# Will this change to a Trainium2 kernel pass its check?

The kernel runs 3 model parts in a row (gte, moonl, ernie) on the 8 cores of one Trainium2 chip. It is written with Tile and Bass and kept as a source tree under src/, which a build step joins into one file. The check builds it, runs it in the instruction-level simulator with the race detector on, and compares the outputs with a reference. The source before the change passes.

## The change

~~~diff
--- a/src/schedule.py
+++ b/src/schedule.py
@@ -29,13 +29,12 @@
 from src.moonl import rows as m_rows
 def loads(k):
     s, gate = k.s, stream.gate
-    values = e_loads.values(k)
-    items = g_loads.own(k) + g_loads.up_w(k) + g_loads.down_w(k) + m_loads.queries(k)
-    items += [gate(s.s_mix, 2 * SENT)] + m_loads.latent(k)
-    items += [gate(s.s_x1, 3 * SENT)] + m_loads.out_w(k) + m_loads.gate_up_w(k)
-    items += [gate(s.s_part, 3 * SENT), gate(s.dn, 4)] + e_loads.keys(k)
-    items += [gate(s.s_lat, 4 * SENT)] + m_loads.down_w(k) + e_loads.small(k) + e_loads.gate_w(k)
-    items += [gate(s.s_mmix, SENT)] + values
+    items = g_loads.own(k) + g_loads.up_w(k) + g_loads.down_w(k) + m_loads.queries(k) + m_loads.latent(k)
+    items += [gate(s.s_mix, 2 * SENT)] + m_loads.out_w(k)
+    items += [gate(s.s_x1, 3 * SENT)] + m_loads.gate_up_w(k) + m_loads.down_w(k)
+    items += [gate(s.s_part, 3 * SENT), gate(s.dn, 4)] + e_loads.keys(k) + e_loads.gate_w(k)
+    items += [gate(s.s_lat, 4 * SENT)] + e_loads.small(k)
+    items += [gate(s.vp, 4)] + e_loads.values(k)
     items += [gate(s.s_h2, 3 * SENT)] + e_loads.queries(k)
     items += [gate(s.kev_a, 8), gate(s.kev_d, 9)] + e_loads.out_w(k)
     items += [gate(s.s_mpart, 3 * SENT), gate(s.s_y, SENT)] + e_loads.up_w(k)
@@ -78,7 +77,7 @@
     m_rows.pool(k)
     e_oproj.pool(k)
     e_mlp.pool(k)
-    for sem, sends in ((s.s_mpart, 3), (s.s_y, 1), (s.sent, 7)):
+    for sem, sends in ((s.s_mmix, 1), (s.s_mpart, 3), (s.s_y, 1), (s.sent, 7)):
         nc.gpsimd.wait_ge(sem, sends * SENT)
 def pe(k):
     k.pid_pe = k.nc.tensor.partition_id()
~~~

## Review

The change reorders the load list in loads(k) and adds a wait on s_mmix to the pool engine. How is the load list consumed, and what do the sync and pool engines do in order?

~~~text
$ cat -n src/schedule.py | sed -n '1,80p'
1	from types import SimpleNamespace
2	from src.common import arena, attention, consts, params, sems, stream
3	from src.common import exchange, warm
4	from src.common.exchange import FIRST_GOT, SENT
5	from src.ernie import attn as e_attn
6	from src.ernie import keys as e_keys
7	from src.ernie import loads as e_loads
8	from src.ernie import mlp as e_mlp
9	from src.ernie import oproj as e_oproj
10	from src.ernie import plan as e_plan
11	from src.ernie import qkv as e_qkv
12	from src.gte import attn as g_attn
13	from src.gte import loads as g_loads
14	from src.gte import mlp as g_mlp
15	from src.gte import oproj as g_oproj
16	from src.gte import plan as g_plan
17	from src.gte import qkv as g_qkv
18	from src.gte import rows as g_rows
19	from src.gte import turn as g_turn
20	from src.moonl import attn as m_attn
21	from src.moonl import inp as m_inp
22	from src.moonl import lift as m_lift
23	from src.moonl import loads as m_loads
24	from src.moonl import mlp as m_mlp
25	from src.moonl import oproj as m_oproj
26	from src.moonl import plan as m_plan
27	from src.moonl import proj as m_proj
28	from src.moonl import reorder as m_reorder
29	from src.moonl import rows as m_rows
30	def loads(k):
31	    s, gate = k.s, stream.gate
32	    values = e_loads.values(k)
33	    items = g_loads.own(k) + g_loads.up_w(k) + g_loads.down_w(k) + m_loads.queries(k)
34	    items += [gate(s.s_mix, 2 * SENT)] + m_loads.latent(k)
35	    items += [gate(s.s_x1, 3 * SENT)] + m_loads.out_w(k) + m_loads.gate_up_w(k)
36	    items += [gate(s.s_part, 3 * SENT), gate(s.dn, 4)] + e_loads.keys(k)
37	    items += [gate(s.s_lat, 4 * SENT)] + m_loads.down_w(k) + e_loads.small(k) + e_loads.gate_w(k)
38	    items += [gate(s.s_mmix, SENT)] + values
39	    items += [gate(s.s_h2, 3 * SENT)] + e_loads.queries(k)
40	    items += [gate(s.kev_a, 8), gate(s.kev_d, 9)] + e_loads.out_w(k)
41	    items += [gate(s.s_mpart, 3 * SENT), gate(s.s_y, SENT)] + e_loads.up_w(k)
42	    return items
43	def sp(k):
44	    nc, s = k.nc, k.s
45	    first = g_loads.inputs(k) + g_loads.out_w(k) + g_loads.gate_w(k)
46	    stream.issue(k, first, window=sems.RING)
47	    k.pid = nc.sync.partition_id()
48	    rest = loads(k)
49	    k.at = stream.places(first + rest)
50	    stream.issue(k, rest, len(first))
51	    for arrived, n, done in ((s.l0, 2, s.done0), (s.l1, 4, s.done1)):
52	        nc.sync.wait_ge(s.rw, n)
53	        nc.sync.wait_ge(arrived, FIRST_GOT)
54	        nc.sync.nop().then_inc(done, 1)
55	def pool(k):
56	    nc, s = k.nc, k.s
57	    consts.pool(k)
58	    g_qkv.pool_fill(k)
59	    g_qkv.pool(k, k.g.wkh, k.g.wk, "wk")
60	    g_turn.pool(k)
61	    g_qkv.pool(k, k.g.wqh, k.g.wq, "wq")
62	    exchange.hello(k)
63	    consts.pool_loads(k)
64	    attention.pool(k, k.ga)
65	    g_attn.pool(k)
66	    g_oproj.pool(k)
67	    m_reorder.pool(k)
68	    g_mlp.pool(k)
69	    m_inp.pool(k)
70	    m_proj.pool(k)
71	    m_lift.pool(k)
72	    g_rows.pool(k)
73	    attention.pool(k, k.ma)
74	    e_mlp.clear(k)
75	    m_attn.pool(k)
76	    m_oproj.pool(k)
77	    m_mlp.pool(k)
78	    m_rows.pool(k)
79	    e_oproj.pool(k)
80	    e_mlp.pool(k)
~~~

What order do the remaining engines follow?

~~~text
$ cat -n src/schedule.py | sed -n '81,160p'
81	    for sem, sends in ((s.s_mpart, 3), (s.s_y, 1), (s.sent, 7)):
82	        nc.gpsimd.wait_ge(sem, sends * SENT)
83	def pe(k):
84	    k.pid_pe = k.nc.tensor.partition_id()
85	    k.nc.tensor.wait_ge(k.s.ones, 1)
86	    warm.keep(k, 6, 7)
87	    g_turn.pe(k, (0, 1, 2))
88	    g_turn.pe_biases(k)
89	    g_qkv.pe(k, 0)
90	    g_turn.pe(k, (3, 4))
91	    g_turn.pe_tables(k)
92	    g_qkv.pe(k, 1)
93	    g_qkv.pe(k, 2)
94	    g_qkv.pe_values(k)
95	    g_attn.pe(k, k.ga)
96	    g_turn.pe_own(k)
97	    params.pe(k)
98	    g_oproj.pe(k)
99	    g_mlp.pe(k)
100	    m_inp.pe(k)
101	    m_proj.pe(k)
102	    g_rows.pe(k)
103	    e_keys.pe(k)
104	    m_lift.pe(k)
105	    m_attn.pe(k, k.ma)
106	    m_oproj.pe(k)
107	    m_mlp.pe(k)
108	    m_rows.pe(k)
109	    e_qkv.pe(k)
110	    e_attn.pe(k)
111	    e_oproj.pe(k)
112	    e_mlp.pe(k)
113	    e_mlp.finish_pe(k)
114	def act(k):
115	    consts.act_loads(k)
116	    k.nc.scalar.preload_act_table_set("natural_log_exp_and_others")
117	    g_turn.act(k)
118	    g_qkv.act(k)
119	    attention.act(k, k.ga)
120	    g_turn.act_own(k)
121	    g_oproj.act(k)
122	    g_mlp.act(k)
123	    m_inp.act(k)
124	    m_proj.act(k)
125	    e_keys.act(k)
126	    m_lift.act(k)
127	    attention.act(k, k.ma)
128	    m_oproj.act(k)
129	    m_mlp.act(k)
130	    m_rows.act(k)
131	    e_qkv.act(k)
132	    e_attn.act(k)
133	    e_oproj.act(k)
134	    e_mlp.act(k)
135	    e_mlp.finish_act(k)
136	def dve(k):
137	    k.pid_dve = k.nc.vector.partition_id()
138	    g_turn.dve(k)
139	    g_qkv.dve(k)
140	    attention.dve(k, k.ga)
141	    params.dve(k)
142	    g_oproj.dve(k)
143	    g_mlp.dve(k)
144	    m_inp.dve(k)
145	    m_proj.dve(k)
146	    g_rows.dve(k)
147	    e_keys.dve(k)
148	    m_lift.dve(k)
149	    attention.dve(k, k.ma)
150	    m_oproj.dve(k)
151	    m_mlp.dve(k)
152	    m_rows.dve(k)
153	    e_qkv.dve(k)
154	    m_rows.dve_land(k)
155	    e_attn.dve(k)
156	    e_oproj.dve(k)
157	    e_mlp.dve(k)
158	    e_mlp.finish_dve(k)
159	def run(tc, ins, outs):
160	    nc = tc.nc
~~~

The schedule imports the three plans. Where are ernie's tiles placed?

~~~text
$ cat -n src/ernie/plan.py | sed -n '1,21p'
1	from src.common.arena import END, KB, W0, W1, W2, W3, stack
2	from src.common.isa import BF, F32, P
3	from src.moonl import plan as moonl
4	LATER = moonl.KEEP["latA"][0]
5	KEEP = {**stack(LATER, LATER + 2 * KB, ("h2R", (24, 1024), BF)), **stack(LATER + 2 * KB, LATER + 5 * KB, ("parts", (P, 8, 192), BF)), **stack(LATER + 5 * KB, LATER + 6 * KB, ("x2A", (P, 8, 24), F32))}
6	KEYS = stack(W0, W1, ("kc", (P, 6, 11, 128), BF), ("ewg", (P, 8, 384), BF))
7	CACHE = stack(W3, W3 + 34 * KB, ("kT", (P, 66, 128), BF), ("vc", (P, 6, 11, 128), BF))
8	PROJ = stack(W3 + 34 * KB, END, ("ewq", (P, 8, 1024), BF))
9	SMALL = stack(W2 + 22 * KB + 512, W3, ("ewk", (P, 8, 128), BF), ("ewv", (P, 8, 128), BF), ("ewd", (P, 3, 1024), BF))
10	OUT = stack(W0, W0 + 17 * KB, ("ewo", (P, 8, 1024), BF))
11	MLP = stack(W2, W3, ("ewu", (P, 8, 384), BF))
12	PARTNER = stack(moonl.BASE, moonl.ACT["x2"][0], ("x6", (P, 2, 8, 3), BF), ("xoR", (P, 8, 3), F32))
13	ACTS = stack(
14	    moonl.ACT["x2"][0], moonl.ACT["mact"][0],
15	    ("esq", (P, 2, 8, 3), BF), ("exg", (P, 2, 8, 3), F32), ("ers", (P, 6), F32), ("eh6", (P, 2, 8, 3), BF), ("qk", (P, 10, 6), F32), ("et", (P, 9, 6), F32), ("eq6", (P, 9, 6), BF),
16	    ("m1", (P, 48), F32), ("m2", (P, 48), F32), ("m3", (48, 1), F32), ("dg", (48, 48), BF), ("pT", (P, 11, 48), BF), ("pn", (P, 48), F32), ("pvn", (P, 48), F32), ("tot", (P, 48), F32),
17	    ("emix", (P, 48), BF), ("xoS", (P, 8, 3), F32), ("ex2", (P, 8, 3), F32), ("esq2", (P, 8, 3), BF), ("exg2", (P, 8, 3), F32), ("ers2", (P, 3), F32), ("eh2", (P, 8, 3), BF), ("h2A", (P, 8, 24), BF),
18	    ("eact", (P, 72), F32), ("ehid", (P, 3, 24), BF), ("epart", (P, 192), BF), ("yT", (P, 8, 24), BF),
19	)
20	ROWS = {**stack(moonl.ACT["mhid"][0], moonl.ACT["mpart"][0], ("erows", (24, 1024), BF)), **stack(moonl.ACT["mact"][0] + 2 * KB, moonl.ACT["mhid"][0], ("hrow", (3, 1024), BF))}
21	PLAN = {**KEEP, **KEYS, **CACHE, **PROJ, **SMALL, **OUT, **MLP, **PARTNER, **ACTS, **ROWS}
~~~

Where are moonl's tiles placed?

~~~text
$ cat -n src/moonl/plan.py | sed -n '1,23p'
1	from src.common.arena import ACTS, ACTS_END, END, KB, LAND, LAND_END, W1, W2, W3, stack
2	from src.common.isa import BF, F32, P
3	KEEP = stack(LAND + 16 * KB, LAND_END, ("land1", (64, 8, 1024), BF), ("latA", (P, 8, 2, 64), BF), ("krA", (96, 8, 64), BF), ("qA", (96, 8, 128), BF))
4	MLP = {**stack(W1, W2, ("mwd", (P, 6, 1024), BF)), **stack(W2, W3, ("mwg", (P, 8, 704), BF), ("mwu", (P, 8, 704), BF))}
5	OUT = stack(W3 + 34 * KB, END, ("mwo", (P, 8, 1024), BF))
6	IN = stack(W3, W3 + 34 * KB, ("wq9", (P, 9, 12, 128), BF), ("wkv", (P, 8, 288), BF), ("lift", (P, 2, 2, 128), BF), ("tab", (64, 2, 16), BF), ("tab8", (64, 2, 8, 16), BF))
7	BASE = ACTS + 1920 + 960 + 1536
8	ATT = stack(
9	    BASE, ACTS_END,
10	    ("msq", (P, 6, 64), BF), ("mxg", (P, 8, 64), F32), ("mrs", (P, 64), F32), ("h", (P, 8, 64), BF), ("csT", (P, 2, 64), BF), ("qn", (P, 8, 64), BF), ("qr", (P, 2, 2, 64), BF),
11	    ("mt", (P, 4, 2, 64), F32), ("kt", (64, 4, 16), F32), ("ss", (64, 1), F32), ("junk", (64, 256), BF), ("lat", (64, 256), BF), ("kr", (64, 32), BF), ("latT", (P, 2, 64), BF),
12	    ("krT", (96, 64), BF), ("latP", (P, 2, 512), BF), ("mq", (P, 2, 512), BF), ("mk", (P, 2, 512), BF), ("mv", (P, 4, 2, 65), BF), ("mpT", (P, 2, 4, 512), BF),
13	    ("mdiag", (P, 8, 128), BF), ("mmx", (P, 8), F32), ("mrc", (P, 2, 4), F32), ("mix", (P, 4, 128), BF),
14	)
15	ACT = stack(
16	    BASE, ACTS_END,
17	    ("mixR", (64, 8, 128), BF), ("x2", (P, 8, 64), F32), ("xg2", (P, 8, 64), F32), ("rs2", (P, 64), F32), ("h2", (P, 4, 8, 64), BF),
18	    ("mact", (P, 2, 512), F32), ("mhid", (P, 6, 256), BF), ("mpart", (P, 3, 512), BF), ("mrecv", (P, 3, 512), BF), ("y1T", (P, 8, 64), BF),
19	)
20	LATE = {**stack(ACT["xg2"][0], ACT["rs2"][0], ("mu", (P, 512), F32)), **stack(ACT["mact"][0], ACT["mhid"][0], ("mrows", (64, 1024), BF)),
21	        **stack(ACT["mpart"][0], ACT["mrecv"][0], ("sq2", (P, 8, 64), BF)), **stack(ACT["mrecv"][0], ACT["y1T"][0], ("mixT", (P, 8, 64), BF))}
22	ACT_END = ACT["y1T"][0] + 1024
23	PLAN = {**KEEP, **MLP, **OUT, **IN, **ATT, **ACT, **LATE}
~~~

Where are gte's tiles placed?

~~~text
$ cat -n src/gte/plan.py | sed -n '1,23p'
1	from src.common.arena import ACTS, ACTS_END, KB, LAND, W0, W1, W2, W3, stack
2	from src.common.isa import BF, F32, P
3	KEEP = stack(LAND, LAND + 16 * KB, ("land0", (80, 8, 768), BF), ("recv", (40, 8, 192), BF))
4	MLP = stack(W0, W1, ("wg", (P, 6, 768), BF), ("wu", (P, 6, 768), BF), ("wd", (P, 6, 768), BF))
5	WO = stack(W1, W2, ("woA", (P, 4, 768), BF), ("woB", (P, 2, 768), BF))
6	IN = stack(
7	    W2, W3,
8	    ("x", (P, 5, 768), BF), ("cs", (P, 2, 5, 32), BF), ("cs4", (P, 5, 2, 128), BF), ("wq", (P, 6, 192), BF), ("wk", (P, 6, 192), BF), ("wv", (P, 6, 192), BF),
9	    ("wqh", (P, 6, 2, 128), BF), ("wkh", (P, 6, 2, 128), BF), ("bv", (1, 192), BF), ("xT", (P, 6, 640), BF),
10	)
11	ATT = stack(
12	    ACTS, ACTS_END,
13	    ("mix", (P, 3, 192), BF), ("cosT", (P, 640), BF), ("sinT", (P, 640), BF), ("raw", (P, 3, 2, 320), BF), ("q", (P, 2, 320), BF), ("qm", (P, 640), BF), ("kk", (P, 2, 640), BF), ("t", (P, 2, 2, 320), BF),
14	    ("v", (P, 5, 3, 65), BF), ("pT", (P, 2, 5, 384), BF), ("diag", (P, 8, 128), BF), ("mx", (P, 8), F32), ("rc", (P, 2, 3), F32),
15	)
16	OWN = stack(ACTS_END - 3 * KB, ACTS_END, ("xo", (80, 768), BF), ("xoT", (P, 6, 80), BF))
17	ACT = stack(
18	    ACTS + 1920, ACTS_END - 3 * KB,
19	    ("y0T", (P, 6, 80), BF), ("rows", (80, 768), BF), ("zb", (P, 6, 80), BF), ("z", (P, 6, 80), F32), ("c", (P, 6, 80), F32), ("xg", (P, 6, 80), F32), ("sq", (P, 6, 80), BF),
20	    ("rs", (P, 80), F32), ("x1", (P, 6, 80), F32), ("x1T", (P, 4, 6, 80), BF), ("act", (P, 2, 320), F32), ("hid", (P, 6, 320), BF), ("part", (P, 3, 480), BF),
21	    ("psum", (P, 3, 480), BF), ("u", (P, 480), F32), ("mT", (P, 6, 80), BF),
22	)
23	PLAN = {**KEEP, **MLP, **WO, **IN, **ATT, **OWN, **ACT}
~~~

The schedule showed semaphores taken from k.s. Where are the gate semaphores in loads(k), apart from s_mpart and s_y, named in src?

~~~text
$ grep -rnE 's_mix|s_x1|s_part|s_lat\b|s_mmix|\bvp\b|\.dn\b|s_h2|kev_' src
src/gte/mlp.py:37:    dve.wait_ge(s.dn, 4)
src/gte/mlp.py:44:        exchange.to_die(k, [(x, g.psum[:, x - 1], g.part[:, x - 1], arrived)], s.s_part)
src/gte/attn.py:47:        exchange.to_all(k, k.g.recv[24 * part : 24 + 16 * part], k.g.mix[64 * part : 64 * part + 64, 0:x], k.s.xa, k.s.s_mix, "rearrange",
src/gte/qkv.py:42:        last.then_inc(s.vp, 1)
src/gte/qkv.py:53:        act.wait_ge(s.vp, i + 1)
src/gte/oproj.py:54:    exchange.to_die(k, [(x, g.x1T[:, x], g.x1T[:, 0], s.xx1) for x in range(1, 4)], s.s_x1)
src/ernie/attn.py:11:    pe.wait_ge(s.kev_d, 9)
src/ernie/attn.py:12:    pe.wait_ge(s.kev_a, 8)
src/ernie/keys.py:13:            pe.wait_ge(s.kev_a if g % 2 else s.kev_d, g // 2 - 1)
src/ernie/keys.py:23:    take(k, k.nc.scalar, k.nc.scalar.copy, k.s.kev_a, 1)
src/ernie/keys.py:25:    take(k, k.nc.vector, k.nc.vector.tensor_copy, k.s.kev_d, 0)
src/moonl/proj.py:67:    for sem, sends in ((s.s_mix, 2), (s.s_x1, 3), (s.s_part, 3)):
src/moonl/proj.py:70:    exchange.to_all(k, m.krA[64:96], m.krT[64:96, :], s.xk, s.s_lat, "repeat", "R p f -> S p R f")
src/moonl/proj.py:72:    exchange.to_all(k, m.latA[:].rearrange("p r t n -> p r (t n)"), m.latT[:].rearrange("p t n -> p (t n)"), s.xl, s.s_lat, "repeat", "R p f -> S p R f")
src/moonl/proj.py:74:    exchange.to_all(k, m.qA[0:64], m.qn[:], s.xn, s.s_lat, "rearrange", "R (h d) S n -> S d R (h n)", h=2)
src/moonl/proj.py:76:    exchange.to_all(k, m.qA[64:96], m.qr[:].rearrange("p x h n -> p x (h n)"), s.xr, s.s_lat, "rearrange", "R (S d) x c -> S (x d) R c", d=16)
src/moonl/mlp.py:29:    dve.wait_ge(s.dn, 8)
src/moonl/attn.py:46:    k.nc.gpsimd.wait_ge(k.s.s_lat, 4 * SENT)
src/moonl/attn.py:48:    exchange.to_all(k, m.mixR[:], m.mix[:], k.s.xm, k.s.s_mmix, "rearrange", "R (S i) b n -> S (b i) R n", i=16)
src/moonl/lift.py:20:    last.then_inc(s.vp, 1)
src/moonl/lift.py:37:    dve.wait_ge(s.vp, 4)
src/moonl/oproj.py:45:    exchange.to_die(k, [(x, k.m.h2[:, x], k.m.h2[:, 0], k.s.xx2) for x in range(1, 4)], k.s.s_h2)
src/schedule.py:34:    items += [gate(s.s_mix, 2 * SENT)] + m_loads.latent(k)
src/schedule.py:35:    items += [gate(s.s_x1, 3 * SENT)] + m_loads.out_w(k) + m_loads.gate_up_w(k)
src/schedule.py:36:    items += [gate(s.s_part, 3 * SENT), gate(s.dn, 4)] + e_loads.keys(k)
src/schedule.py:37:    items += [gate(s.s_lat, 4 * SENT)] + m_loads.down_w(k) + e_loads.small(k) + e_loads.gate_w(k)
src/schedule.py:38:    items += [gate(s.s_mmix, SENT)] + values
src/schedule.py:39:    items += [gate(s.s_h2, 3 * SENT)] + e_loads.queries(k)
src/schedule.py:40:    items += [gate(s.kev_a, 8), gate(s.kev_d, 9)] + e_loads.out_w(k)
src/common/mlp.py:44:    last.then_inc(s.dn, 1)
src/common/mlp.py:48:        act.wait_ge(s.dn, d0 + x)
src/common/sems.py:5:    "qk", "raw", "rp", "vp", "vv",
src/common/sems.py:10:    "kp", "kev_a", "kev_d", "eq", "er", "erp", "es", "em", "emp", "ew", "ev", "en", "eo", "er2", "er3", "ex", "eg", "eh", "ed", "ef", "ey",
src/common/sems.py:13:    "s_mix", "s_x1", "s_part", "s_lat", "s_mmix", "s_h2", "s_mpart", "s_y",
~~~

The plans place vc at W3+16896, 16896 bytes long, over the tail of wq9, wkv, lift, tab and part of tab8; the old guard was s_mmix, the new one vp at 4. Further hazards: mwd over woA and woB under s_x1, mwo at W3+34 KB under s_mix, latent loads ungated, the s_mmix drain. Which lift matmul raises vp, and what reads lift afterwards?

~~~text
$ cat -n src/moonl/lift.py | sed -n '1,48p'
1	from src.common.exchange import GOT
2	from src.common.stream import landed
3	def blocks(ap):
4	    return ap.rearrange("p (b r i) -> p b r i", b=4, r=8)
5	def from_cores(ap):
6	    return ap.rearrange("p r (b i) -> p b r i", b=4)
7	def pe(k):
8	    pe, m, s = k.nc.tensor, k.m, k.s
9	    landed(k, pe, "mlift")
10	    pe.wait_ge(s.lp, 2)
11	    for h in range(2):
12	        for t in range(2):
13	            last = pe.matmul(k.bank.f32(h, 512, rows=(0, 64)), m.lift[:, t, h, 0:64], m.latP[:, t, :], start=t == 0, stop=t == 1)
14	        last.then_inc(s.kn, 1)
15	    pe.wait_ge(s.qx, 1)
16	    for b in range(4):
17	        for t in range(2):
18	            last = pe.matmul(k.bank.f32(2, 512)[:, 128 * b : 128 * b + 128].rearrange("p (h e) -> p h e", h=2), m.latP[:, t, b * 128 : b * 128 + 128],
19	                             m.lift[:, t, :, 64:128], start=t == 0, stop=t == 1)
20	    last.then_inc(s.vp, 1)
21	def act(k):
22	    act, m, s = k.nc.scalar, k.m, k.s
23	    for h in range(2):
24	        act.wait_ge(s.kn, h + 1)
25	        act.copy(m.mk[0:64, h, :], k.bank.f32(h, 512, rows=(0, 64))).then_inc(s.ke, 1)
26	    act.wait_ge(s.xn, GOT)
27	    act.wait_ge(s.xr, GOT)
28	    act.copy(blocks(m.mq[0:96, 1]), from_cores(m.qA[:, :, 64:128])).then_inc(s.qo_a, 1)
29	def dve(k):
30	    dve, m, s = k.nc.vector, k.m, k.s
31	    dve.wait_ge(s.xl, GOT)
32	    for t in range(2):
33	        dve.tensor_copy(blocks(m.latP[:, t]), from_cores(m.latA[:, :, t])).then_inc(s.lp, 1)
34	    dve.wait_ge(s.xn, GOT)
35	    dve.wait_ge(s.xr, GOT)
36	    dve.tensor_copy(blocks(m.mq[0:96, 0]), from_cores(m.qA[:, :, 0:64])).then_inc(s.qo_d, 1)
37	    dve.wait_ge(s.vp, 4)
38	    dve.tensor_copy(m.mv[:, :, :, 0:64], k.bank.f32(2, 512).rearrange("p (b h e) -> p b h e", b=4, h=2)).then_inc(s.vv, 1)
39	def pool(k):
40	    pool, m, s = k.nc.gpsimd, k.m, k.s
41	    pool.memset(m.mv[:, :, :, 64:65], 1.0).then_inc(s.ones, 1)
42	    pool.wait_ge(s.ones, 3)
43	    for t in (m.mq, m.mk):
44	        pool.memset(t[96:128], 0.0).then_inc(s.ones, 1)
45	    pool.wait_ge(s.ones, 5)
46	    pool.wait_ge(s.xk, GOT)
47	    for h in range(2):
48	        pool.tensor_copy(blocks(m.mk[64:96, h]), from_cores(m.krA[64:96])).then_inc(s.ko, 1)
~~~

The grep showed gte/qkv.py line 42 also incrementing vp, which decides whether 4 can be met before the lift. How many increments does that file make, and what do they follow?

~~~text
$ cat -n src/gte/qkv.py | sed -n '1,80p'
1	from concourse import bass
2	from src.common.isa import ACT, ALU, spread
3	from src.common.stream import landed
4	BANKS = ((4, 5), (6, 7), (0, 1))
5	VBANKS = ((2, (0, 1)), (3, (2, 3)), (4, (4,)))
6	def block_bank(k, b, part):
7	    return k.bank.f32(BANKS[b][part], 320)
8	def v_bank(k, i):
9	    bank, tiles = VBANKS[i]
10	    return k.bank.f32(bank, 192 * len(tiles)).rearrange("p (t n) -> p t n", n=192)
11	def pe(k, b):
12	    pe, g, s = k.nc.tensor, k.g, k.s
13	    mine = k.pid_pe % 2
14	    if b == 0:
15	        pe.wait_ge(s.xt_d, 2)
16	        pe.wait_ge(s.xt_a, 1)
17	        pe.wait_ge(s.wh, 4)
18	        pe.wait_ge(s.par, 1)
19	    elif b == 1:
20	        pe.wait_ge(s.xt_a, 2)
21	        pe.wait_ge(s.xt_d, 3)
22	    else:
23	        pe.wait_ge(s.wh, 8)
24	    cols = bass.ds(mine * 320, 320) if b == 2 else slice(320 * b, 320 * b + 320)
25	    w = g.wqh if b == 2 else g.wkh
26	    for part in range(2):
27	        for t in range(6):
28	            last = pe.matmul(block_bank(k, b, part), w[:, t, part, :], g.xT[:, t, cols], start=t == 0, stop=t == 5)
29	        last.then_inc(s.qk, 1)
30	def pe_values(k):
31	    pe, g, s = k.nc.tensor, k.g, k.s
32	    landed(k, pe, "wv")
33	    landed(k, pe, "bv")
34	    pe.wait_ge(s.tab, 2)
35	    for i, (_, tiles) in enumerate(VBANKS):
36	        if i == 2:
37	            pe.wait_ge(s.raw, 1)
38	        for j, tile in enumerate(tiles):
39	            pe.matmul(v_bank(k, i)[:, j], k.c.ones[0:1, :], g.bv[:], start=True, stop=False)
40	            for t in range(6):
41	                last = pe.matmul(v_bank(k, i)[:, j], g.xT[:, t, tile * 128 : tile * 128 + 128], g.wv[:, t, :], start=False, stop=t == 5)
42	        last.then_inc(s.vp, 1)
43	def act(k):
44	    act, g, s = k.nc.scalar, k.g, k.s
45	    act.wait_ge(s.par, 1)
46	    for b in range(3):
47	        for part in range(2):
48	            act.wait_ge(s.qk, 2 * b + part + 1)
49	            j = 2 * part + (b < 2)
50	            act.activation(g.raw[:, b, part, :], block_bank(k, b, part), ACT.Identity, bias=k.c.qkb[:, j : j + 1]).then_inc(s.raw, 1)
51	    act.wait_ge(s.ones, 2)
52	    for i, (_, tiles) in enumerate(VBANKS):
53	        act.wait_ge(s.vp, i + 1)
54	        act.copy(g.v[:, tiles[0] : tiles[-1] + 1, :, 0:64], v_bank(k, i).rearrange("p t (h d) -> p t h d", h=3)).then_inc(s.vv, 1)
55	def rotate(k, b, out, cols):
56	    dve, g, s = k.nc.vector, k.g, k.s
57	    both = lambda ap: spread(ap, 1, 2)
58	    dve.wait_ge(s.rp, 4 * b)
59	    dve.wait_ge(s.raw, 2 * b + 2)
60	    x = g.raw[:, b]
61	    dve.tensor_tensor(g.t[:, 1][0:64], x[64:128], both(g.sinT[64:128, cols]), op=ALU.mult).then_inc(s.rp, 1)
62	    dve.tensor_tensor(g.t[:, 1][64:128], x[0:64], both(g.sinT[0:64, cols]), op=ALU.mult).then_inc(s.rp, 1)
63	    dve.tensor_tensor(g.t[:, 0], x, both(g.cosT[:, cols]), op=ALU.mult).then_inc(s.rp, 1)
64	    dve.wait_ge(s.rp, 4 * b + 3)
65	    dve.tensor_tensor(out, g.t[:, 0], g.t[:, 1], op=ALU.add).then_inc(s.rp, 1)
66	def dve(k):
67	    dve, g, s = k.nc.vector, k.g, k.s
68	    dve.wait_ge(s.tab, 2)
69	    for b in range(2):
70	        cols = slice(320 * b, 320 * b + 320)
71	        rotate(k, b, g.kk[:, :, cols], cols)
72	    rotate(k, 2, g.q[:], bass.ds(k.pid_dve % 2 * 320, 320))
73	    dve.wait_ge(s.rp, 12)
74	    for j, (out, cols) in enumerate(((slice(0, 320), slice(0, 320)), (slice(320, 384), slice(256, 320)), (slice(384, 640), slice(0, 256)))):
75	        dve.tensor_scalar(g.qm[:, out], g.q[:, 0, cols], k.c.pick[:, min(j, 1) : min(j, 1) + 1], None, op0=ALU.mult).then_inc(s.rp, 1)
76	def pool(k, dst, src, name):
77	    pool, s = k.nc.gpsimd, k.s
78	    rows = dst[:].rearrange("p t b (x h d) -> p t b x h d", x=2, h=2)
79	    cols = src[:].rearrange("p t (h x d) -> p t h x d", h=3, x=2)
80	    landed(k, pool, name)
~~~

The grep showed s_lat sends in moonl/proj.py at lines 70 to 76. Who reads wq9, wkv, tab and tab8 there, and which waits order them?

~~~text
$ cat -n src/moonl/proj.py | sed -n '1,76p'
1	from src.common import exchange
2	from src.common.consts import col
3	from src.common.exchange import SENT
4	from src.common.isa import ACT, ALU, cast, spread
5	from src.common.rope import rotate
6	from src.common.stream import landed
7	def pe(k):
8	    pe, m, s = k.nc.tensor, k.m, k.s
9	    landed(k, pe, "mwkv")
10	    pe.wait_ge(s.no, 4)
11	    for bank, cols in ((1, slice(0, 256)), (4, slice(256, 288))):
12	        ps = k.bank.f32(bank, cols.stop - cols.start, rows=(0, 64))
13	        for t in range(8):
14	            last = pe.matmul(ps, m.h[:, t, :], m.wkv[:, t, cols], start=t == 0, stop=t == 7)
15	        last.then_inc(s.lt, 1)
16	    pe.wait_ge(s.ro, 24)
17	    pr = k.bank.f32(3, 256).rearrange("p (j n) -> p j n", j=4)
18	    pn = k.bank.f32(2, 512).rearrange("p (j n) -> p j n", j=8)
19	    def tile(out, j):
20	        for t in range(8):
21	            last = pe.matmul(out, m.wq9[:, t, j, :], m.h[:, t, :], start=t == 0, stop=t == 7)
22	        return last
23	    for j in range(4):
24	        last = tile(pr[:, j, :], 8 + j)
25	    last.then_inc(s.qk, 1)
26	    for j in range(2):
27	        tile(pn[:, j, :], j)
28	    pe.wait_ge(s.rk, 6)
29	    pe.wait_ge(s.mtc, 1)
30	    pe.transpose(k.bank.bf(5, 64, rows=(64, 96)), m.kr[:], k.c.id[:64, :64]).then_inc(s.ltt, 1)
31	    pe.wait_ge(s.la, 4)
32	    for t in range(2):
33	        last = pe.transpose(k.bank.bf(6, 128)[:, 64 * t : 64 * t + 64], m.lat[:, t * 128 : t * 128 + 128], k.c.id[:64, :64])
34	    last.then_inc(s.ltt, 1)
35	    for j in range(2, 8):
36	        last = tile(pn[:, j, :], j)
37	    last.then_inc(s.qk, 1)
38	def act(k):
39	    act, m, s = k.nc.scalar, k.m, k.s
40	    act.wait_ge(s.lt, 1)
41	    act.activation(m.junk[:], k.bank.f32(1, 256, rows=(0, 64)), ACT.Square, accum_out=m.ss[:]).then_inc(s.la, 1)
42	    act.wait_ge(s.la, 1)
43	    act.activation(m.ss[:], m.ss[:], ACT.Ln, bias=k.c.eps[0:64, 1:2], scale=1.0 / 256).then_inc(s.la, 1)
44	    act.wait_ge(s.la, 2)
45	    act.activation(m.ss[:], m.ss[:], ACT.Exp, scale=-0.5).then_inc(s.la, 1)
46	    act.wait_ge(s.ltt, 1)
47	    act.copy(m.krT[64:96, :], k.bank.bf(5, 64, rows=(64, 96))).then_inc(s.lx, 1)
48	    act.wait_ge(s.qk, 8)
49	    act.copy(m.qn[:].rearrange("p j n -> p (j n)"), k.bank.f32(2, 512)).then_inc(s.qx, 1)
50	def dve(k):
51	    dve, m, s = k.nc.vector, k.m, k.s
52	    dve.wait_ge(s.lt, 2)
53	    pk = k.bank.f32(4, 32, rows=(0, 64))
54	    rotate(dve, s.rk, 0, (m.kr[:, 0:16], m.kr[:, 16:32]), pk[:, 0:16], pk[:, 16:32], m.tab[:, 0, :], m.tab[:, 1, :], [m.kt[:, j] for j in range(4)])
55	    dve.wait_ge(s.la, 3)
56	    dve.tensor_scalar(m.lat[:], k.bank.f32(1, 256, rows=(0, 64)), m.ss[:], None, op0=ALU.mult).then_inc(s.la, 1)
57	    dve.wait_ge(s.ltt, 2)
58	    pl = k.bank.bf(6, 128).rearrange("p (t n) -> p t n", t=2)
59	    dve.tensor_tensor(m.latT[:], pl, cast(col(k, "moonl_g_c"), 64), op=ALU.mult).then_inc(s.lz, 1)
60	    dve.wait_ge(s.qk, 7)
61	    dve.wait_ge(s.mtc, 1)
62	    halves = k.bank.f32(3, 256).rearrange("p (h x n) -> p h x n", h=2, x=2)
63	    cos, sin = (spread(m.csT[:, j], 1, 2) for j in range(2))
64	    rotate(dve, s.rq, 0, (m.qr[:, 0], m.qr[:, 1]), halves[:, :, 0], halves[:, :, 1], cos, sin, [m.mt[:, j] for j in range(4)])
65	def pool(k):
66	    pool, m, s = k.nc.gpsimd, k.m, k.s
67	    for sem, sends in ((s.s_mix, 2), (s.s_x1, 3), (s.s_part, 3)):
68	        pool.wait_ge(sem, sends * SENT)
69	    pool.wait_ge(s.lx, 1)
70	    exchange.to_all(k, m.krA[64:96], m.krT[64:96, :], s.xk, s.s_lat, "repeat", "R p f -> S p R f")
71	    pool.wait_ge(s.lz, 1)
72	    exchange.to_all(k, m.latA[:].rearrange("p r t n -> p r (t n)"), m.latT[:].rearrange("p t n -> p (t n)"), s.xl, s.s_lat, "repeat", "R p f -> S p R f")
73	    pool.wait_ge(s.qx, 1)
74	    exchange.to_all(k, m.qA[0:64], m.qn[:], s.xn, s.s_lat, "rearrange", "R (h d) S n -> S d R (h n)", h=2)
75	    pool.wait_ge(s.rq, 6)
76	    exchange.to_all(k, m.qA[64:96], m.qr[:].rearrange("p x h n -> p x (h n)"), s.xr, s.s_lat, "rearrange", "R (S d) x c -> S (x d) R c", d=16)
~~~

Lift line 20 is the fourth vp increment after three from gte/qkv.py line 42 (VBANKS has three entries), and it follows all lift reads on PE; the grepped vp lines are complete. tab8 is still open. The schedule runs moonl/inp.py before proj. Who writes and reads tab8 and tab there?

~~~text
$ cat -n src/moonl/inp.py | sed -n '1,34p'
1	from src.common import warm
2	from src.common.consts import col
3	from src.common.isa import ALU, cast, spread
4	from src.common.norms import rms_act, rms_dve, rms_pe
5	from src.common.stream import landed
6	TILES = [0, 1, 2, 3, 4, 5, 0, 1]
7	def x(k, first, last):
8	    return k.g.y0T[:, TILES[first] : TILES[last] + 1, 0:64]
9	def act(k):
10	    m = k.m
11	    k.nc.scalar.wait_ge(k.s.no, 3)
12	    rms_act(k, 2, 0, x(k, 0, 5), m.msq[:], m.mrs[:], k.bank.f32(0, 64), 8, k.c.eps[:, 1:2])
13	def pe(k):
14	    pe, m, s = k.nc.tensor, k.m, k.s
15	    pe.wait_ge(s.mt8, 1)
16	    pt = k.bank.bf(5, 128)
17	    for j in range(2):
18	        last = pe.transpose(pt[:, 64 * j : 64 * j + 64], m.tab8[:, j].rearrange("p r d -> p (r d)"), k.c.id[:64, :64])
19	    last.then_inc(s.mtp, 1)
20	    rms_pe(k, 2, 0, m.msq[:], k.bank.f32(0, 64), TILES)
21	    warm.keep(k, 5, 7)
22	def dve(k):
23	    dve, m, s = k.nc.vector, k.m, k.s
24	    gain = col(k, "moonl_g_a")
25	    dve.wait_ge(s.no, 3)
26	    dve.tensor_tensor(m.mxg[:, 0:6], x(k, 0, 5), cast(gain[:, 0:6], 64), op=ALU.mult)
27	    dve.tensor_tensor(m.mxg[:, 6:8], x(k, 6, 7), cast(gain[:, 6:8], 64), op=ALU.mult).then_inc(s.ng, 1)
28	    dve.wait_ge(s.mtp, 1)
29	    dve.tensor_copy(m.csT[:].rearrange("p j n -> p (j n)"), k.bank.bf(5, 128)).then_inc(s.mtc, 1)
30	    rms_dve(k, 2, 0, m.mxg[:], m.mrs[:], m.h[:])
31	def pool(k):
32	    pool, m, s = k.nc.gpsimd, k.m, k.s
33	    landed(k, pool, "mtab")
34	    pool.tensor_copy(m.tab8[:], spread(m.tab[:], 2, 8)).then_inc(s.mt8, 1)
~~~

The plans put mwd over woA and woB, and its gate is now s_x1 at 3 sends. Does the x1T send in gte/oproj.py follow every read of woA and woB?

~~~text
$ cat -n src/gte/oproj.py | sed -n '1,54p'
1	from src.common import exchange, norms, warm
2	from src.common.consts import col
3	from src.common.exchange import GOT
4	from src.common.stream import landed
5	def out(k):
6	    return k.bank.f32(0, 480).rearrange("p (t n) -> p t n", t=6)
7	def sums(k, bank):
8	    return k.bank.f32(bank, 80), k.bank.f32(bank, 80, at=80)
9	def pe(k):
10	    pe, g, s = k.nc.tensor, k.g, k.s
11	    landed(k, pe, "gwo")
12	    pe.wait_ge(s.pcd, 3)
13	    warm.keep(k, 6, 5)
14	    pe.wait_ge(s.xa, 2 * GOT)
15	    blocks = [(half, j) for half in range(2) for j in range(4)]
16	    for half, j in blocks:
17	        pe.transpose(turned(k)[:, j, 40 * half : 40 * half + 40], g.recv[:, 2 * j + half, 0:128], k.c.id[:40, :40])
18	    for half, j in sorted(blocks, key=lambda b: b[1] % 2):
19	        rows = slice(64 * (j % 2), 64 * (j % 2) + 64)
20	        last = pe.transpose(turned(k)[rows, 4 + j // 2, 40 * half : 40 * half + 40], g.recv[:, 2 * j + half, 128:192], k.c.id[:40, :40])
21	    last.then_inc(s.mtd, 1)
22	    warm.keep(k, 2, 5)
23	    pe.wait_ge(s.mtd, 2)
24	    for m in range(6):
25	        for j in range(6):
26	            w = g.woA[:, j] if j < 4 else g.woB[:, j - 4]
27	            last = pe.matmul(out(k)[:, m, :], w[:, m * 128 : m * 128 + 128], g.mT[:, j, :], start=j == 0, stop=j == 5)
28	    last.then_inc(s.op, 1)
29	    norms.ln_pe(k, 0, 0, g.zb[:], g.sq[:], sums(k, 1), 5)
30	    warm.keep(k, 7, 5)
31	def turned(k):
32	    return k.bank.bf(2, 480).rearrange("p (t n) -> p t n", t=6)
33	def act(k):
34	    g = k.g
35	    k.nc.scalar.wait_ge(k.s.mtd, 1)
36	    halves = lambda ap: ap.rearrange("p t (x n) -> p t x n", x=2)
37	    for part, x in ((0, 3), (1, 2)):
38	        src = halves(turned(k))[..., 24 * part : 24 + 16 * part].rearrange("p t h (x j) -> p t h x j", j=8)
39	        dst = halves(g.mT[:]).rearrange("p t h (x j) -> p t h x j", j=8)[..., part::2, :]
40	        for half in range(2):
41	            last = k.nc.scalar.copy(dst[:, :, half], src[:, :, half])
42	    last.then_inc(k.s.mtd, 1)
43	    norms.ln_act(k, 0, 0, g.c[:], g.sq[:], g.rs[:], sums(k, 1), k.c.eps[:, 0:1])
44	def dve(k):
45	    dve, g, s = k.nc.vector, k.g, k.s
46	    dve.wait_ge(s.own, 2)
47	    dve.wait_ge(s.op, 1)
48	    norms.ln_dve_sum(k, 0, out(k), g.xoT[:], g.zb[:], g.z[:])
49	    norms.ln_dve(k, 0, 0, g.z[:], g.c[:], g.xg[:], g.rs[:], sums(k, 1), col(k, "gte_b_a"), (g.x1T[:, 0], g.x1[:]))
50	def pool(k):
51	    g, s = k.g, k.s
52	    norms.ln_pool(k, 0, 0, g.c[:], g.xg[:], col(k, "gte_g_a"))
53	    k.nc.gpsimd.wait_ge(s.no, 1)
54	    exchange.to_die(k, [(x, g.x1T[:, x], g.x1T[:, 0], s.xx1) for x in range(1, 4)], s.s_x1)
~~~

The schedule runs reorder.py on the pool engine, and PE waits for ro at 24 before it reads wq9, whose tail vc overlays. Does the ro wait at 24 cover all its writes?

~~~text
$ cat -n src/moonl/reorder.py | sed -n '1,11p'
1	from src.common.stream import landed
2	def pool(k):
3	    pool, m, s = k.nc.gpsimd, k.m, k.s
4	    landed(k, pool, "mwq")
5	    for t in range(8):
6	        pool.wait_ge(s.ro, 3 * t)
7	        src = m.wq9[:, t + 1].rearrange("p j n -> p (j n)").rearrange("p (h r e) -> p h r e", h=2, r=8)
8	        pool.tensor_copy(m.wq9[:, t, 0:8].rearrange("p r (h e) -> p h r e", h=2), src[:, :, :, 0:64]).then_inc(s.ro, 1)
9	        for h in range(2):
10	            out = m.wq9[:, t, 8 + 2 * h : 10 + 2 * h].rearrange("p x (r d) -> p x r d", r=8)
11	            pool.tensor_copy(out, src[:, h, :, 64:96].rearrange("p r (x d) -> p x r d", x=2)).then_inc(s.ro, 1)
~~~

The hazards on the mwo and latent loads are closed by lines shown above.

## Verdict

1. The change reorders the sync queue. vc is gated by vp at 4 instead of s_mmix; mwd by s_x1, mwo by s_mix; latent loads lose their gate.
2. The weightiest risk is vc, at W3+16896 to W3+33792, over the tail of wq9, wkv, lift, tab and most of tab8. vp gets three increments in gte/qkv.py line 42 and its fourth at moonl/lift.py line 20, after PE's last lift read. PE reads wq9 and wkv earlier. Pool's wq9 copies precede ro 24, its tab8 copy precedes mt8, and DVE's tab rotation precedes rk 6; PE waits on all three.
3. mwd covers woA and woB. The x1T send counted by s_x1 follows op, raised after their last read.
4. mwo lies at W3+34 KB, where the plans place just the later ewq. The latent tiles lie beside wq9, with no gte tile there.
5. No cycle was found: lift's latent exchange needs loads that stand ahead of the vp gate.
6. m.mix, at BASE+27200, lies past ACT's end at BASE+24832, and pool now drains s_mmix. ewk, ewv and ewd keep the s_lat gate.
7. Likely result: it passes.

Forecast: passes.

## The check

~~~text
tile_stack_gte_moonl_ernie.py: 43 modules, 1728 lines
Relative error of output 0 in the simulator: 3.685e-03
Relative error of output 1 in the simulator: 6.470e-03
Relative error of output 2 in the simulator: 8.131e-03
1 passed
~~~

## What the pass rests on

The check answered that the changed kernel passes. The safety of the vc load rests on the fourth vp increment, from src/moonl/lift.py line 20. Does the kernel fail when the gate accepts the three increments of src/gte/qkv.py line 42?

The gate of vp at 4 holds the vc loads until PE has finished its last matmul on m.lift (src/moonl/lift.py lines 18 to 20). At 3 the gte value matmuls alone meet it. The s_lat gate ahead of it counts this core's own sends and does not order the lift matmuls. The last vc piece, W3+30976 to W3+33792, covers lift at W3+32256 to W3+33280, so that its write should be unordered with PE's reads of lift: a data race.

~~~diff
--- a/src/schedule.py
+++ b/src/schedule.py
@@ -34,7 +34,7 @@
     items += [gate(s.s_x1, 3 * SENT)] + m_loads.gate_up_w(k) + m_loads.down_w(k)
     items += [gate(s.s_part, 3 * SENT), gate(s.dn, 4)] + e_loads.keys(k) + e_loads.gate_w(k)
     items += [gate(s.s_lat, 4 * SENT)] + e_loads.small(k)
-    items += [gate(s.vp, 4)] + e_loads.values(k)
+    items += [gate(s.vp, 3)] + e_loads.values(k)
     items += [gate(s.s_h2, 3 * SENT)] + e_loads.queries(k)
     items += [gate(s.kev_a, 8), gate(s.kev_d, 9)] + e_loads.out_w(k)
     items += [gate(s.s_mpart, 3 * SENT), gate(s.s_y, SENT)] + e_loads.up_w(k)
~~~

The build should succeed, and the simulator's race detector should stop the run with a RaceCondition between the sync queue's DMA write of vc and a PE matmul reading lift in the same bytes.

~~~text
tile_stack_gte_moonl_ernie.py: 43 modules, 1728 lines
E   concourse.bass_interp.WorkerRaceCondition: Worker process crashed during simulation: 1 (exit code 1), 7 (exit code 1)
E   Worker 1 raised bass_rust.RaceCondition: Single-core race (core 0)
E   READ(timed_kernel/lift_169) without proper synchronization with prior op WRITE(timed_kernel/vc_216) that updates ring9 to 96, but this READ only waited on ring9 >= 80. The prior op is SDMA packets on HWDGE queue of SP (qSPDynamicHW) engines 0,1,2,3,4,5,6,7,8,9,10,11,12,13,14,15 (#69 on engine 0).
E   Prior Instruction I-449 :  SP DMACopy wait:S[ring3]>=96 out=[dt.bfloat16@timed_kernel/vc_216_set+7040:[[8448, 128], [1, 1408]], R64[SP_bcreg0_lo:SP_bcreg0_hi]] in=[dt.bfloat16@ernie_v_past_set:R[SP_tmp_8194][[1408, 128], [1, 1408]], R64[SP_bcreg0_lo:SP_bcreg0_hi]] queue=qSPDynamicHW mode=Copy oob_is_err=True cce_op=AluOpType.bypass single_packet=False ant_dge_precooked=True  update:S[ring9]+=16 layer=timed_kernel
E   Current Instruction I-6371 :  PE Matmult wait:S[lp]>=2 out=[dt.float32@banks_set:[[4096, 64], [1, 512]]] in=[dt.bfloat16@timed_kernel/latP_187_set:[[1024, 128], [1, 512]], dt.bfloat16@timed_kernel/lift_169_set:[[512, 128], [1, 64]]] start_tensor_calc=True stop_tensor_calc=False tile_size=(128, 64) tile_position=(0, 0)  layer=timed_kernel
E   Prior WRITE AP: PhysicalAccessPattern(ap=[[8448, 128], [1, 1408]], offset=7040, dtype=dt.bfloat16, dynamic_ap_info=None, memref='timed_kernel/vc_216', memsetref='timed_kernel/vc_216_set', shape_register=None, bass_ap=None)
E   Current READ AP: PhysicalAccessPattern(ap=[[512, 128], [1, 64]], offset=0, dtype=dt.bfloat16, dynamic_ap_info=None, memref='timed_kernel/lift_169', memsetref='timed_kernel/lift_169_set', shape_register=None, bass_ap=None)
E   Shadow view of prior WRITE:1223
E   Shadow view of current READ:1253
E   Prior Instruction Traceback:
E     File "test_sim_stack_gte_moonl_ernie.py", line 1161, in test_tile_stack_gte_moonl_ernie
E       _rtest()
E     File "test_sim_stack_gte_moonl_ernie.py", line 867, in test_tile_stack_gte_moonl_ernie
E       _ret = tile_stack_gte_moonl_ernie_kernel(tc, ins, outs)
E     File "src/main.py:6, in tile_stack_gte_moonl_ernie_kernel
E       schedule__run(tc, ins, outs)
E     File "src/schedule.py:169, in schedule__run
E       program(k)
E     File "src/schedule.py:49, in schedule__sp
E       common_stream__issue(k, rest, len(first))
E     File "src/common/stream.py:21, in common_stream__issue
E       sp.dma_start(a, b).then_inc(ring[i % common_sems__RING], 16)
E   Current Instruction Traceback:
E     File "test_sim_stack_gte_moonl_ernie.py", line 1161, in test_tile_stack_gte_moonl_ernie
E       _rtest()
E     File "test_sim_stack_gte_moonl_ernie.py", line 867, in test_tile_stack_gte_moonl_ernie
E       _ret = tile_stack_gte_moonl_ernie_kernel(tc, ins, outs)
E     File "src/main.py:6, in tile_stack_gte_moonl_ernie_kernel
E       schedule__run(tc, ins, outs)
E     File "src/schedule.py:169, in schedule__run
E       program(k)
E     File "src/schedule.py:103, in schedule__pe
E       moonl_lift__pe(k)
E     File "src/moonl/lift.py:13, in moonl_lift__pe
E       last = pe.matmul(k.bank.f32(h, 512, rows=(0, 64)), m.lift[:, t, h, 0:64], m.latP[:, t, :], start=t == 0, stop=t == 1)
E   caused by RuntimeError: in instruction I-6371: OpDebugInfo(OpDebugInfoData { op_name: None, tensorizer_id: None, filename: Some("tile_stack_gte_moonl_ernie.py"), lineno: Some(1256), bass_funcname: Some("moonl_lift__pe"), kernel_name: Some("test_tile_stack_gte_moonl_ernie:timed_kernel"), 
E   (The other workers' errors are in this exception's `raised`, and on stderr.)
1 failed
~~~

## Why

In src/schedule.py the sync queue loads vc behind the gate vp at 4; the last piece of vc overlaps lift. src/gte/qkv.py line 42 raises vp three times; the fourth increment, src/moonl/lift.py line 20, comes with PE's last matmul reading lift. The changed kernel passed. With the gate at 3, the race detector reported a RaceCondition on core 0: PE's read of lift at src/moonl/lift.py line 13 against the DMA write of vc at element offset 7040. This bears out the fourth increment for lift; the runs do not isolate the gates of mwd, ewg and mwo, the ungated latent loads or the added s_mmix wait. In these runs, loading vc over lift held behind s_mmix before the change and behind vp at 4 after it, and failed behind a count that earlier gte matmuls already met.

Read before the verdict: src/schedule.py:1-80, src/schedule.py:81-160, src/ernie/plan.py:1-21, src/moonl/plan.py:1-23, src/gte/plan.py:1-23, src/moonl/lift.py:1-48, src/gte/qkv.py:1-80, src/moonl/proj.py:1-76, src/moonl/inp.py:1-34, src/gte/oproj.py:1-54, src/moonl/reorder.py:1-11.
